# Will this change to a Trainium2 kernel pass its check?

The kernel runs 3 model parts in a row (w2v, aftf, olmo1) on the 8 cores of one Trainium2 chip. It is written with Tile and Bass and kept as a source tree under src/, which a build step joins into one file. The check builds it, runs it in the instruction-level simulator with the race detector on, and compares the outputs with a reference. The source before the change passes.

## The change

~~~diff
--- a/src/aftf/load.py
+++ b/src/aftf/load.py
@@ -3,17 +3,19 @@
 def vectors(K):
     nc, i, s = K.nc, K.ins, K.A["vec2_b"]
     for name, c, n in (("g_a", GA, 8), ("b_a", BA, 8), ("b_q", BQ, 1), ("b_k", BK, 1), ("b_v", BV, 1), ("g_m", GM, 8), ("b_m", BM, 8)):
-        nc.scalar.dma_start(out=s[:, c : c + n], in_=i["aftf_" + name][:].rearrange("(p k) -> p k", k=n))
-    nc.scalar.dma_start(out=s[:, BUP : BUP + 4], in_=i["aftf_b_mup"][:].rearrange("(j p) -> p j", p=128), allow_slow_non_contiguous=True)
-    nc.gpsimd.tensor_copy(K.A["vec2"][:, 0:39], s[:, 0:39])
-    nc.scalar.dma_start(out=K.A["bkrow"][:, :], in_=i["aftf_b_k"][:].unsqueeze(0))
+        nc.sync.dma_start(out=s[:, c : c + n], in_=i["aftf_" + name][:].rearrange("(p k) -> p k", k=n))
+    nc.sync.dma_start(out=s[:, BUP : BUP + 4], in_=i["aftf_b_mup"][:].rearrange("(j p) -> p j", p=128), allow_slow_non_contiguous=True)
+    nc.sync.dma_start(out=K.A["bkrow"][:, :], in_=i["aftf_b_k"][:].unsqueeze(0))
+def cast(K):
+    K.nc.gpsimd.tensor_copy(K.A["vec2"][:, 0:39], K.A["vec2_b"][:, 0:39])
 def biases(K):
     nc, i = K.nc, K.ins
-    nc.scalar.dma_start(out=K.A["bo2"][:, :], in_=i["aftf_b_o"][:].unsqueeze(0).broadcast_to([64, 1024]))
-    nc.scalar.dma_start(out=K.A["bd2"][:, :], in_=i["aftf_b_mdown"][:].unsqueeze(0).broadcast_to([64, 1024]))
+    nc.sync.dma_start(out=K.A["bo2"][:, :], in_=i["aftf_b_o"][:].unsqueeze(0).broadcast_to([64, 1024]))
+    nc.sync.dma_start(out=K.A["bd2"][:, :], in_=i["aftf_b_mdown"][:].unsqueeze(0).broadcast_to([64, 1024]))
+def positions(K):
+    return [blocked(K, "pos", "aftf_pos")]
 def early(K):
     return [
-        blocked(K, "pos", "aftf_pos"),
         *(folded(K, f"w{n}2", "aftf_w_" + n) for n in "kvq"),
         folded(K, "wup2", "aftf_w_mup"),
         blocked(K, "wdn2", "aftf_w_mdown"),
--- a/src/aftf/mix.py
+++ b/src/aftf/mix.py
@@ -1,4 +1,5 @@
 from src.aftf.config import BQ, BV
+from src.aftf.near import columns
 from src.common.section import section
 from src.common.types import ACTF, ALU, AX
 def project(K, s, bank, w, bias_row=None):
@@ -21,8 +22,7 @@
     nc = K.nc
     s.pe.wait(ready)
     for r in range(4):
-        cols = slice(128 * r, 512)
-        step = nc.tensor.matmul(K.A.bank(bank)[:, cols], lhsT=src[:, r, :], rhs=K.A["nearT"][:, r, cols], start=r == 0, stop=r == 3, skip_group_check=True)
+        step = nc.tensor.matmul(K.A.bank(bank)[:, 128 * r : 512], lhsT=src[:, r, :], rhs=K.A["nearT"][:, columns(r)], start=r == 0, stop=r == 3, skip_group_check=True)
     return s.pe.tick(step)
 def run(K):
     nc, a = K.nc, K.A
--- a/src/aftf/near.py
+++ b/src/aftf/near.py
@@ -1,5 +1,8 @@
 from src.common.section import section
 from src.common.types import ACTF, ALU, AX
+def columns(r):
+    start = (0, 512, 896, 1152)[r]
+    return slice(start, start + 512 - 128 * r)
 def run(K):
     nc, a = K.nc, K.A
     pos, nearT, m = a["pos"], a["nearT"], a["negmax"]
@@ -18,7 +21,7 @@
             for t in range(r, 4):
                 step = nc.tensor.transpose(ps[:, 128 * t : 128 * t + 128], pos[:, t, 128 * r : 128 * r + 128], a["ident"][:, :])
             s.dve.wait(s.pe.tick(step))
-            emptied.append(s.dve.tick(nc.vector.tensor_copy(nearT[:, r, 128 * r : 512], ps[:, 128 * r : 512])))
+            emptied.append(s.dve.tick(nc.vector.tensor_copy(nearT[:, columns(r)], ps[:, 128 * r : 512])))
         s.last(s.pe, pos, a["ident"])
         s.last(s.act, m)
         s.last(s.dve, nearT, a.pair[2])
--- a/src/aftf/plan.py
+++ b/src/aftf/plan.py
@@ -2,7 +2,7 @@
 KB = 1024
 PLAN = {
     "pos": (42 * KB, (128, 4, 512), BF16, 0, 9),
-    "nearT": (16 * KB, (128, 4, 512), BF16, 6, 10),
+    "nearT": (156 * KB + 256, (128, 1280), BF16, 0, 10),
     "wq2": (22 * KB, (128, 8, 128), BF16, 0, 10),
     "wk2": (24 * KB, (128, 8, 128), BF16, 0, 10),
     "wv2": (20 * KB, (128, 8, 128), BF16, 0, 10),
@@ -10,7 +10,7 @@
     "wdn2": (34 * KB, (128, 4, 1024), BF16, 0, 14),
     "wo2": (70 * KB, (128, 8, 1024), BF16, 8, 12),
     "x1_s": (123 * KB + 512, (128, 8, 64), BF16, 8, 10),
-    "x1_d": (135 * KB, (128, 8, 512), BF16, 0, 10),
+    "x1_d": (135 * KB, (128, 8, 512), BF16, 7, 10),
     "heT": (62 * KB, (128, 512), BF16, 10, 10),
     "hvT": (63 * KB, (128, 512), BF16, 10, 10),
     "sig": (64 * KB, (128, 512), BF16, 10, 10),
@@ -30,9 +30,9 @@
     "bo2": (199 * KB, (64, 1024), BF16, 5, 8),
     "bd2": (201 * KB, (64, 1024), BF16, 5, 15),
     "vec2": (197 * KB + 160, (128, 40), F32, 0, 15),
-    "vec2_b": (198 * KB, (128, 40), BF16, 0, 5),
+    "vec2_b": (198 * KB, (128, 40), BF16, 0, 7),
     "stg2": (197 * KB + 512, (128, 3, 16), F32, 4, 15),
-    "negmax": (198 * KB + 512, (128, 8), F32, 5, 10),
+    "negmax": (198 * KB + 512, (128, 8), F32, 0, 10),
     "bkrow": (198 * KB + 128, (1, 128), BF16, 0, 10),
 }
 
--- a/src/common/arena.py
+++ b/src/common/arena.py
@@ -17,7 +17,7 @@
         check(plan)
         base = nc.lookup_mloc(slab).addr
         self.t = {n: nc.alloc_sbuf_tensor_at(n, list(s), t, offset=base + o) for n, (o, s, t, _, _) in plan.items()}
-        for name, shape in (("y0_root", [1280, 1024]), ("y1_root", [512, 1024]), ("y2_root", [256, 2048])):
+        for name, shape in (("y0_root", [1280, 1024]), ("y1_root", [512, 1024]), ("y2_root0", [128, 2048]), ("y2_root1", [128, 2048])):
             self.t[name] = nc.dram_tensor(name, shape, BF16)
         self.pair = [nc.alloc_psum_tensor(f"pair{i}", [128, 2, 512], F32) for i in range(PAIRS)]
     def __getitem__(self, name):
--- a/src/common/project.py
+++ b/src/common/project.py
@@ -1,16 +1,22 @@
 from src.common import norms
 from src.common.section import section
 from src.common.types import ALU
-def run(K, p):
-    nc, a = K.nc, K.A
-    mix, w, x, z, T = a[p.mix], a[p.w], a[p.x], a[p.z], p.T
-    sc = a[p.scratch][0:T, p.row, :]
+def matmuls(K, p):
+    nc, a, T = K.nc, K.A, p.T
+    mix, w = a[p.mix], a[p.w]
     with section(K, "project_" + p.x) as s:
         for half in range(2):
+            for r in range(8):
+                cols = slice(512 * half, 512 * half + 512)
+                mm = nc.tensor.matmul(a.bank(p.bank + half)[0:T, :], lhsT=mix[:, r, :], rhs=w[:, r, cols], start=r == 0, stop=r == 7)
+            s.pe.tick(mm)
+        s.last(s.pe, mix, w, a.pair[p.bank // 2])
+def norm(K, p):
+    nc, a, T = K.nc, K.A, p.T
+    x, z, sc = a[p.x], a[p.z], a[p.scratch][0:T, p.row, :]
+    with section(K, "norm_" + p.x) as s:
+        for half in range(2):
             ps, cols = a.bank(p.bank + half), slice(512 * half, 512 * half + 512)
-            for r in range(8):
-                mm = nc.tensor.matmul(ps[0:T, :], lhsT=mix[:, r, :], rhs=w[:, r, cols], start=r == 0, stop=r == 7)
-            s.dve.wait(s.pe.tick(mm))
             s.dve.wait(s.dve.tick(nc.vector.tensor_tensor(out=x[:, cols], in0=x[:, cols], in1=ps[0:T, :], op=ALU.add)))
             ready = s.dve.tick(nc.vector.bn_stats(out=sc[:, 2 + 6 * half : 8 + 6 * half], in_=x[:, cols]))
         ready = norms.rstd(s, nc, sc, p.eps, a["power"][0:T, 0:1], norms.mean_var(s, nc, sc, ready))
@@ -18,7 +24,6 @@
         ready = s.dve.tick(norms.normalize(nc, z[0:T, :], x[:, :], sc))
         s.pool.wait(ready)
         s.pool.tick(nc.gpsimd.tensor_tensor(out=x[:, :], in0=x[:, :], in1=a[p.after][0:T, :], op=ALU.add))
-        s.last(s.pe, mix, w)
         s.last(s.dve, z, a.pair[p.bank // 2])
         s.last(s.pool, x, a[p.scratch], a["power"], a[p.after])
 def columns(K, p):
--- a/src/common/stores.py
+++ b/src/common/stores.py
@@ -5,8 +5,8 @@
         return [(rows(dst, first, step, 32 * rank, 32), src[32 * h : 32 * h + 32, :]) for h, (first, step) in enumerate(stripes)]
     exchange.to_root(K, dst, parts)
 def send_columns(K, dst, src):
-    exchange.to_root(K, dst, lambda rank: [(dst[:, 256 * rank : 256 * rank + 256].rearrange("(i p) n -> p i n", i=2), src[:, :, :])])
-def store(K, out, src):
+    exchange.to_root(K, dst, lambda rank: [(dst[:, 256 * rank : 256 * rank + 256], src[:, :])])
+def store(K, out, src, row=0):
     with K.tc.If(K.rank == 0):
-        K.nc.sync.dma_start(out=K.outs[out][:, :], in_=src[:, :])
+        K.nc.sync.dma_start(out=K.outs[out][row : row + src.shape[0], :], in_=src[:, :])
 
--- a/src/olmo1/down.py
+++ b/src/olmo1/down.py
@@ -5,23 +5,19 @@
     nc.gpsimd.memset(f[:, :], 0.0)
     nc.gpsimd.affine_select(out=f[:, :], in_=f[:, :], pattern=[[-1, 224]], compare_op=ALU.not_equal, fill=1.0, base=96, channel_multiplier=1)
     nc.gpsimd.tensor_copy(b[:, :], f[:, :])
-def run(K):
+def run(K, i):
     nc, a = K.nc, K.A
-    sel, res, y, dn = a["sel"], a["res3"], a["y3"], [a[f"dn{q}"] for q in range(4)]
-    with section(K, "down_olmo1") as s:
-        hid = [a[f"hid3_d{q}"] for q in range(4)]
-        out = [a.bank(4 + 2 * i)[:, 0:256] for i in range(2)]
-        for i in range(2):
-            for r in range(4):
-                nc.tensor.matmul(out[i], lhsT=sel[:, 96 - 32 * r : 224 - 32 * r], rhs=res[:, 4 * i + r, :], start=r == 0, stop=False)
+    sel, res, y, out = a["sel"], a["res3"], a[f"y3_{i}"], a.bank(4 + 2 * i)[:, 0:256]
+    with section(K, f"down_olmo1_{i}") as s:
+        for r in range(4):
+            nc.tensor.matmul(out, lhsT=sel[:, 96 - 32 * r : 224 - 32 * r], rhs=res[:, 4 * i + r, :], start=r == 0, stop=False)
         for j in range(8):
-            for i in range(2):
-                for r in range(8):
-                    c = 256 * (j % 2) + 128 * i
-                    step = nc.tensor.matmul(out[i], lhsT=hid[j // 2][:, r, c : c + 128], rhs=dn[j // 2][:, r, j % 2, :], start=False, stop=j == 7 and r == 7)
-                if j == 7:
-                    s.dve.wait(s.pe.tick(step))
-                    s.dve.tick(nc.vector.tensor_copy(y[:, i, :], out[i]))
-        s.last(s.pe, *hid, sel, res, *dn)
-        s.last(s.dve, y, a.pair[2], a.pair[3])
+            hid, dn, c = a[f"hid3_d{j // 2}"], a[f"dn{j // 2}"], 256 * (j % 2) + 128 * i
+            for r in range(8):
+                step = nc.tensor.matmul(out, lhsT=hid[:, r, c : c + 128], rhs=dn[:, r, j % 2, :], start=False, stop=j == 7 and r == 7)
+            s.last(s.pe, hid, dn)
+        s.dve.wait(s.pe.tick(step))
+        s.dve.tick(nc.vector.tensor_copy(y[:, :], out))
+        s.last(s.pe, sel, res)
+        s.last(s.dve, y, a.pair[2 + i])
 
--- a/src/olmo1/load.py
+++ b/src/olmo1/load.py
@@ -1,7 +1,8 @@
 def vectors(K):
     nc, s = K.nc, K.A["vec3_b"]
-    nc.scalar.dma_start(out=s[:, :].rearrange("p (h k) -> p h k", h=2), in_=K.ins["olmo1_g_m"][:].rearrange("(h p k) -> p h k", h=2, k=8))
-    nc.gpsimd.tensor_copy(K.A["vec3"][:, :], s[:, :])
+    nc.sync.dma_start(out=s[:, :].rearrange("p (h k) -> p h k", h=2), in_=K.ins["olmo1_g_m"][:].rearrange("(h p k) -> p h k", h=2, k=8))
+def cast(K):
+    K.nc.gpsimd.tensor_copy(K.A["vec3"][:, :], K.A["vec3_b"][:, :])
 def gate_up(K, q):
     c, loads = slice(256 * q, 256 * q + 256), []
     for w, src in (("gate", "w_gate"), ("upw", "w_up")):
--- a/src/olmo1/plan.py
+++ b/src/olmo1/plan.py
@@ -3,19 +3,19 @@
 GATE_AT = (0, 46, 86, 70)
 DOWN_AT = (26, 34, 181, 143)
 PLAN = {
-    **{f"gate{i}": (GATE_AT[i] * KB, (128, 2, 8, 256), BF16, (8, 9, 12, 13)[i], 16) for i in range(4)},
-    **{f"upw{i}": (GATE_AT[i] * KB + 8 * KB, (128, 2, 8, 256), BF16, (8, 9, 12, 13)[i], 16) for i in range(4)},
+    **{f"gate{i}": (GATE_AT[i] * KB, (128, 2, 8, 256), BF16, (2, 2, 12, 13)[i], 16) for i in range(4)},
+    **{f"upw{i}": (GATE_AT[i] * KB + 8 * KB, (128, 2, 8, 256), BF16, (2, 2, 12, 13)[i], 16) for i in range(4)},
     **{f"dn{i}": (DOWN_AT[i] * KB, (128, 8, 2, 256), BF16, (15, 15, 14, 14)[i], 17) for i in range(4)},
     "z3_s": (67 * KB, (128, 16, 32), BF16, 15, 16),
     "z3_d": (135 * KB, (128, 8, 512), BF16, 11, 16),
     "sel": (44 * KB, (32, 224), BF16, 14, 17),
     "sel_f": (45 * KB, (32, 224), F32, 14, 14),
     "res3": (20 * KB, (32, 8, 256), BF16, 16, 17),
-    **{f"hid3_s{q}": ((173 + q) * KB, (128, 2, 256), BF16, 16, 17) for q in range(4)},
+    **{f"hid3_s{q}": ((62 + q) * KB, (128, 2, 256), BF16, 16, 17) for q in range(4)},
     **{f"hid3_d{q}": ((102 + 8 * q) * KB, (128, 8, 512), BF16, 16, 17) for q in range(4)},
-    "sg0": (178 * KB, (128, 256), F32, 16, 16),
-    "sg1": (179 * KB, (128, 256), F32, 16, 16),
-    "y3": (177 * KB, (128, 2, 256), BF16, 17, 17),
+    "sg0": (193 * KB, (128, 256), F32, 16, 16),
+    "sg1": (194 * KB, (128, 256), F32, 16, 16),
+    **{f"y3_{i}": (66 * KB + 512 * i, (128, 256), BF16, 17, 17) for i in range(2)},
     "y2c": (16 * KB, (32, 8, 256), BF16, 15, 17),
     "vec3": (197 * KB + 320, (128, 16), F32, 0, 15),
     "vec3_b": (197 * KB + 384, (128, 16), BF16, 0, 5),
--- a/src/schedule.py
+++ b/src/schedule.py
@@ -22,94 +22,104 @@
             stages(K)
 def stages(K):
     a, load_ = K.A, K.stream.issue
-    A, B, (C, D) = GROUP["A"], GROUP["B"], aftf_groups.STRIPES
+    A, B, (C, D), P = GROUP["A"], GROUP["B"], aftf_groups.STRIPES, aftf_groups.PROJECT
     load_(K, "first", load.first(K))
     load.vectors(K)
     load.biases(K)
+    load_(K, "heads", aftf_load.positions(K) + load.heads(K))
     consts.make(K)
-    with exchange.round_of(K, 9, "h0_d0", "h0_d1", "mixA_d", "mixB_d", "hA_d", "hB_d", "pA_d0", "pA_d1", "x1_d"):
+    with exchange.round_of(K, 7, "h0_d0", "h0_d1", "mixA_d", "mixB_d", "hA_d", "pA_d0", "pA_d1"):
         w2v_enter.run(K, 0)
-        load.cast(K)
+        load.cast(K, 0, 16)
         for b in range(2):
             project.columns(K, w2v_enter.COLUMNS[b])
             gather_rows(K, f"h0_d{b}", f"h0_s{b}")
             if b == 0:
                 w2v_enter.run(K, 1)
+        load.cast(K, 16, 39)
         load.residual(K)
+        near.run(K)
         qkv.run(K, 0)
         qkv.run(K, 1, load.second(K) + aftf_load.early(K))
+        aftf_load.vectors(K)
+        olmo1_load.vectors(K)
+        aftf_load.biases(K)
         both = attend.Attend(K, (w2v.A, w2v.B))
         attend.steps(K, both, 12)
         scatter(K, "mixA_d", "mixA_s")
-        aftf_load.vectors(K)
-        olmo1_load.vectors(K)
-        aftf_load.biases(K)
-        attend.steps(K, both, 3)
-        project.run(K, A)
-        attend.steps(K, both, 2)
+        attend.steps(K, both, 4)
+        project.matmuls(K, A)
+        project.norm(K, A)
         project.columns(K, A)
         gather_rows(K, "hA_d", "hA_s")
-        attend.steps(K, both, 4)
-        mlp.run(K, A, range(4))
+        attend.steps(K, both, 5)
+        mlp.run(K, A, range(4), loads=olmo1_load.gate_up(K, 0) + olmo1_load.gate_up(K, 1))
         mlp.run(K, A, downs=range(4), beside=both)
         scatter(K, "pA_d0", "pA_s0")
         mlp.run(K, A, downs=range(4, 8))
         scatter(K, "pA_d1", "pA_s1")
         scatter(K, "mixB_d", "mixB_s")
-        near.run(K)
+        aftf_load.cast(K)
+        olmo1_load.cast(K)
+    with exchange.round_of(K, 5, "x1_d", "hB_d", "mix2_d", "h2_d0", "h2_d1"):
         finish.run(K, A)
         enter.run(K, a["yA"])
-        load_(K, "olmo1_0", olmo1_load.gate_up(K, 0))
-        project.run(K, B)
+        project.matmuls(K, B)
         project.columns(K, aftf_groups.ENTER)
         gather_rows(K, "x1_d", "x1_s")
+        project.norm(K, B)
         project.columns(K, B)
         gather_rows(K, "hB_d", "hB_s")
         load_(K, "aftf_late", aftf_load.late(K))
-    mix.run(K)
-    mlp.run(K, B, range(4), loads=olmo1_load.gate_up(K, 1))
-    with exchange.round_of(K, 11, "y0_root", "mix2_d", "h2_d0", "h2_d1", "p2_0_d0", "p2_0_d1", "p2_1_d0", "p2_1_d1", "pB_d0", "pB_d1", "z3_d"):
+        mix.run(K)
         scatter(K, "mix2_d", "mix2_s")
-        mlp.run(K, B, downs=(0, 1, 2, 3))
-        project.run(K, aftf_groups.PROJECT)
-        mlp.run(K, B, downs=(4, 5))
+        mlp.run(K, B, range(3))
+        project.matmuls(K, P)
+        project.norm(K, P)
+        mlp.run(K, B, (3,))
         for p in (C, D):
             project.columns(K, p)
             gather_rows(K, p.hd, p.h)
-        mlp.run(K, B, downs=(6, 7))
-        mlp.run(K, C, range(4), range(4), loads=olmo1_load.gate_up(K, 2) + olmo1_load.gate_up(K, 3))
+        mlp.run(K, B, downs=(0, 1, 2, 3))
+    with exchange.round_of(K, 8, "y0_root", "p2_0_d0", "p2_0_d1", "p2_1_d0", "p2_1_d1", "pB_d0", "pB_d1", "z3_d"):
+        mlp.run(K, C, range(4), range(4), loads=olmo1_load.gate_up(K, 3))
         scatter(K, "p2_0_d0", "p2_0_s0")
         mlp.run(K, C, downs=range(4, 8))
         scatter(K, "p2_0_d1", "p2_0_s1")
         mlp.run(K, D, range(4))
         finish.run(K, C)
         olmo1_enter.run(K, a["y2"])
-        mlp.run(K, D, downs=range(2))
+        mlp.run(K, B, downs=(4, 5))
         olmo1_enter.columns(K)
         exchange.gather(K, a["z3_d"][:, :, :], a["z3_s"][:, :, :].rearrange("p c t -> p (c t)"))
+        mlp.run(K, B, downs=(6, 7))
         scatter(K, "pB_d0", "pB_s0")
         scatter(K, "pB_d1", "pB_s1")
-        mlp.run(K, D, downs=range(2, 8))
+        mlp.run(K, D, downs=range(8), loads=olmo1_load.gate_up(K, 2))
         scatter(K, "p2_1_d0", "p2_1_s0")
         scatter(K, "p2_1_d1", "p2_1_s1")
         stores.send_stripes(K, a["y0_root"], w2v.A.stripes, a["yA"])
+        gateup.quarter(K, 0)
         finish.run(K, B)
         finish.run(K, D)
-    with exchange.round_of(K, 8, "y0_root", "y1_root", "res3", "hid3_d0", "hid3_d1", "hid3_d2", "hid3_d3", "y2_root"):
+    with exchange.round_of(K, 9, "y0_root", "y1_root", "res3", "hid3_d0", "hid3_d1", "hid3_d2", "hid3_d3", "y2_root0", "y2_root1"):
         scatter(K, "res3", "y2c")
         down.selector(K)
         load_(K, "olmo1_4", olmo1_load.down(K, 0) + olmo1_load.down(K, 1) + olmo1_load.down(K, 2) + olmo1_load.down(K, 3))
         for q in range(4):
-            gateup.quarter(K, q)
+            if q:
+                gateup.quarter(K, q)
             exchange.gather(K, a[f"hid3_d{q}"][:, :, :], a[f"hid3_s{q}"][:, :, :].rearrange("p j t -> p (j t)"))
-            if q == 0:
+            if q == 1:
                 stores.send_stripes(K, a["y0_root"], w2v.B.stripes, a["yB"])
                 stores.send_stripes(K, a["y1_root"], ((0, 1), (256, 1)), a["y2"])
         stores.store(K, 0, a["y0_root"])
         stores.store(K, 1, a["y1_root"])
-        down.run(K)
-        stores.send_columns(K, a["y2_root"], a["y3"])
-    stores.store(K, 2, a["y2_root"])
+        for i in range(2):
+            down.run(K, i)
+            stores.send_columns(K, a[f"y2_root{i}"], a[f"y3_{i}"])
+    for i in range(2):
+        stores.store(K, 2, a[f"y2_root{i}"], 128 * i)
 def gather_rows(K, dst, src):
     exchange.gather(K, K.A[dst][:, :, :], K.A[src][:, :, :].rearrange("p k t -> p (k t)"))
 def scatter(K, dst, src):
--- a/src/w2v/load.py
+++ b/src/w2v/load.py
@@ -13,16 +13,18 @@
         t = K.A[f"x{g.name}b"]
         for h, (start, step) in enumerate(g.stripes):
             out.append((t, t[32 * h : 32 * h + 32, :], rows(x, start, step, K.rank * 32, 32)))
-    return out + [folded(K, f"w{n}1", "w2v_w_" + n) for n in "vkq"]
+    return out
+def heads(K):
+    return [folded(K, f"w{n}1", "w2v_w_" + n) for n in "vkq"]
 def second(K):
     return [blocked(K, "wo1", "w2v_w_o"), folded(K, "wup1", "w2v_w_up"), blocked(K, "wdn1", "w2v_w_down")]
 def vectors(K):
     nc, i, s = K.nc, K.ins, K.A["vec1_b"]
-    for name, c, n in (("g_a", GA, 8), ("b_a", BA, 8), ("b_q", BQ, 1), ("b_k", BK, 1), ("b_v", BV, 1), ("g_m", GM, 8), ("b_m", BM, 8)):
+    for name, c, n in (("g_a", GA, 8), ("b_a", BA, 8), ("b_v", BV, 1), ("b_k", BK, 1), ("b_q", BQ, 1), ("g_m", GM, 8), ("b_m", BM, 8)):
         nc.scalar.dma_start(out=s[:, c : c + n], in_=i["w2v_" + name][:].rearrange("(p k) -> p k", k=n))
     nc.scalar.dma_start(out=s[:, BUP : BUP + 4], in_=i["w2v_b_up"][:].rearrange("(j p) -> p j", p=128), allow_slow_non_contiguous=True)
-def cast(K):
-    K.nc.gpsimd.tensor_copy(K.A["vec1"][:, 0:39], K.A["vec1_b"][:, 0:39])
+def cast(K, c0, c1):
+    K.nc.gpsimd.tensor_copy(K.A["vec1"][:, c0:c1], K.A["vec1_b"][:, c0:c1])
 def biases(K):
     nc, i, a = K.nc, K.ins, K.A
     nc.scalar.dma_start(out=a["bo1"][:, :], in_=i["w2v_b_o"][:].unsqueeze(0).broadcast_to([96, 1024]))
--- a/src/w2v/plan.py
+++ b/src/w2v/plan.py
@@ -1,22 +1,22 @@
 from src.common.types import BF16, F32
 KB = 1024
 PLAN = {
-    **{f"xe{b}": ((155 + 2 * b) * KB, (80, 1024), BF16, 0, 0) for b in range(2)},
-    **{f"h0_s{b}": (159 * KB + 1280 * b, (128, 8, 80), BF16, 0, 1) for b in range(2)},
+    **{f"xe{b}": ((46 + 2 * b) * KB, (80, 1024), BF16, 0, 0) for b in range(2)},
+    **{f"h0_s{b}": (50 * KB + 1280 * b, (128, 8, 80), BF16, 0, 1) for b in range(2)},
     **{f"h0_d{b}": (10 * KB * b, (128, 8, 640), BF16, 0, 1) for b in range(2)},
     "wq1": (121 * KB, (128, 8, 128), BF16, 0, 1),
     "wk1": (123 * KB, (128, 8, 128), BF16, 0, 1),
     "wv1": (125 * KB, (128, 8, 128), BF16, 0, 1),
     "vT": (190 * KB, (128, 640), BF16, 1, 1),
-    "qA": (46 * KB, (128, 512), BF16, 1, 6),
-    "qB": (47 * KB, (128, 768), BF16, 1, 6),
-    "kT": (48 * KB + 512, (128, 1280), BF16, 1, 6),
-    "v": (51 * KB, (128, 10, 128), BF16, 1, 6),
-    "p0": (54 * KB, (128, 640), BF16, 2, 6),
-    "p1": (54 * KB + 1280, (128, 640), BF16, 2, 6),
-    "p2": (54 * KB + 2560, (128, 640), BF16, 2, 6),
-    "p3": (54 * KB + 3840, (128, 640), BF16, 2, 6),
-    **{f"pT{i}": ((0, 181)[i // 2] * KB + 4480 * (i % 2), (128, 5, 448), BF16, 2, 6) for i in range(4)},
+    "qA": (135 * KB, (128, 512), BF16, 1, 6),
+    "qB": (136 * KB, (128, 768), BF16, 1, 6),
+    "kT": (137 * KB + 512, (128, 1280), BF16, 1, 6),
+    "v": (140 * KB, (128, 10, 128), BF16, 1, 6),
+    "p0": (142 * KB + 512, (128, 640), BF16, 2, 6),
+    "p1": (142 * KB + 1792, (128, 640), BF16, 2, 6),
+    "p2": (142 * KB + 3072, (128, 640), BF16, 2, 6),
+    "p3": (142 * KB + 4352, (128, 640), BF16, 2, 6),
+    **{f"pT{i}": ((181 * KB, 147 * KB + 512)[i // 2] + 4480 * (i % 2), (128, 5, 448), BF16, 2, 6) for i in range(4)},
     "wo1": (70 * KB, (128, 8, 1024), BF16, 0, 7),
     "wup1": (86 * KB, (128, 8, 512), BF16, 0, 9),
     "wdn1": (94 * KB, (128, 4, 1024), BF16, 0, 11),
@@ -31,8 +31,8 @@
     "hA_s": (121 * KB, (128, 8, 64), BF16, 4, 6),
     "hB_s": (122 * KB, (128, 8, 96), BF16, 7, 9),
     "hA_d": (127 * KB, (128, 8, 512), BF16, 0, 6),
-    "hB_d": (143 * KB, (128, 8, 768), BF16, 0, 9),
-    "hidA": (155 * KB, (128, 4, 512), BF16, 6, 6),
+    "hB_d": (143 * KB, (128, 8, 768), BF16, 7, 9),
+    "hidA": (159 * KB, (128, 4, 512), BF16, 6, 6),
     "hidB": (159 * KB, (128, 4, 768), BF16, 9, 11),
     **{f"pA_s{h}": (165 * KB + 4096 * h, (128, 8, 256), BF16, 6, 8) for h in range(2)},
     **{f"pA_d{h}": (173 * KB + 4096 * h, (128, 8, 256), BF16, 0, 8) for h in range(2)},
@@ -40,7 +40,7 @@
     **{f"pB_d{h}": (143 * KB + 6144 * h, (128, 8, 384), BF16, 11, 13) for h in range(2)},
     "yA": (193 * KB, (64, 1024), BF16, 8, 10),
     "yB": (195 * KB, (96, 1024), BF16, 13, 14),
-    "vec1_b": (199 * KB, (128, 40), BF16, 0, 0),
+    "vec1_b": (199 * KB, (128, 40), BF16, 0, 1),
     "vec1": (197 * KB, (128, 40), F32, 0, 13),
     "bo1": (66 * KB, (96, 1024), BF16, 0, 1),
     "bd1": (68 * KB, (96, 1024), BF16, 0, 13),
~~~

## Review

The change moves whole tiles in the plans and adds loads to load_ and mlp.run in src/schedule.py. Which lines of src/common define issue, loads= and the section helper, so that the guards of the moved tiles can be traced?

~~~text
$ grep -rnE 'def |loads|stream|class ' src/common
src/common/section.py:3:def whole(t):
src/common/section.py:5:class Clock:
src/common/section.py:6:    def __init__(self, section, engine, sem):
src/common/section.py:8:    def tick(self, step):
src/common/section.py:12:    def wait(self, *marks):
src/common/section.py:17:class Section:
src/common/section.py:18:    def __init__(self, nc, sems, done):
src/common/section.py:19:        self.done, self.at_end, self.loads = done, {}, {}
src/common/section.py:23:    def free(self, mark, *tensors):
src/common/section.py:25:    def last(self, clock, *tensors):
src/common/section.py:28:    def close(self):
src/common/section.py:35:def section(K, name):
src/common/arena.py:4:def width(shape, dtype):
src/common/arena.py:9:def check(plan):
src/common/arena.py:15:class Arena:
src/common/arena.py:16:    def __init__(self, nc, slab, plan):
src/common/arena.py:23:    def __getitem__(self, name):
src/common/arena.py:25:    def bank(self, i):
src/common/arena.py:27:    def half(self, i):
src/common/stream.py:3:class Stream:
src/common/stream.py:4:    def __init__(self, tc):
src/common/stream.py:7:    def put(self, K, s, loads, *marks):
src/common/stream.py:9:        for tensor, dst, src in loads:
src/common/stream.py:11:            n = s.loads.get(sem.num, 0)
src/common/stream.py:14:            s.loads[sem.num] = n + 16
src/common/stream.py:18:    def issue(self, K, name, loads):
src/common/stream.py:20:            self.put(K, s, loads)
src/common/stream.py:21:def folded(K, name, src, k=8):
src/common/stream.py:24:def blocked(K, name, src):
src/common/mlp.py:3:def chunks(T):
src/common/mlp.py:6:class Banks:
src/common/mlp.py:7:    def __init__(self, K, s):
src/common/mlp.py:9:    def take(self, n):
src/common/mlp.py:13:    def give(self, mark):
src/common/mlp.py:16:def up(K, s, p, banks, tiles):
src/common/mlp.py:31:def down(K, s, p, banks, tiles):
src/common/mlp.py:47:def run(K, p, ups=(), downs=(), beside=None, loads=()):
src/common/mlp.py:56:                    K.stream.put(K, s, loads, (s.pe, 1))
src/common/project.py:4:def run(K, p):
src/common/project.py:24:def columns(K, p):
(62 lines in all)
~~~

The grep showed Stream.put and issue at src/common/stream.py:7-20, the loads argument at src/common/mlp.py:47-56 and Section at src/common/section.py:17-35. How does mlp.run place the loads it takes, and which instructions and marks does put wait on, now that mlp.run for group A also loads gate0 and gate1?

~~~text
$ cat -n src/common/mlp.py | sed -n '1,75p'
1	from src.common.section import section
2	from src.common.types import ACTF
3	def chunks(T):
4	    n = 8 if 8 * T <= 512 else 4
5	    return [(r, n) for r in range(0, 8, n)]
6	class Banks:
7	    def __init__(self, K, s):
8	        self.K, self.s, self.i, self.emptied = K, s, 0, []
9	    def take(self, n):
10	        self.s.pe.wait(*self.emptied[-2:-1] if self.i > 1 else ())
11	        self.i += 1
12	        return self.K.A.bank(6 + (self.i - 1) % 2)[:, 0:n]
13	    def give(self, mark):
14	        self.emptied.append(mark)
15	        return mark
16	def up(K, s, p, banks, tiles):
17	    nc, a, T = K.nc, K.A, p.T
18	    h, w, hid = a[p.hd], a[p.wup], a[p.hid]
19	    for j in tiles:
20	        for r0, nr in chunks(T):
21	            ps = banks.take(nr * T)
22	            for k in range(8):
23	                cols = h[:, r0 : r0 + nr, T * k : T * k + T]
24	                mm = nc.tensor.matmul(ps, lhsT=w[:, k, 128 * j : 128 * j + 128], rhs=cols, start=k == 0, stop=k == 7)
25	            s.act.wait(s.pe.tick(mm))
26	            b, out = a[p.vec][:, p.bup + j : p.bup + j + 1], hid[:, j, r0 * T : r0 * T + nr * T]
27	            s.last(s.pe, h, w)
28	            s.last(s.act, hid, a[p.vec], a.pair[3])
29	            banks.give(s.act.tick(nc.scalar.activation(out=out, in_=ps, func=ACTF.Gelu_apprx_tanh, bias=b)))
30	            yield
31	def down(K, s, p, banks, tiles):
32	    nc, a, T = K.nc, K.A, p.T
33	    w, hid = a[p.wdn], a[p.hid]
34	    s.pe.wait(*banks.emptied[-1:])
35	    for j in tiles:
36	        for r0, nr in chunks(T):
37	            ps = banks.take(nr * T)
38	            for k in range(4):
39	                mm = nc.tensor.matmul(ps, lhsT=w[:, k, 128 * j : 128 * j + 128], rhs=hid[:, k, r0 * T : r0 * T + nr * T], start=k == 0, stop=k == 3)
40	            e, copy = ((s.dve, nc.vector.tensor_copy), (s.act, nc.scalar.copy))[banks.i % 2]
41	            e.wait(s.pe.tick(mm))
42	            out = a[f"{p.ps}{j // 4}"]
43	            s.last(s.pe, w, hid)
44	            s.last(e, out, a.pair[3])
45	            banks.give(e.tick(copy(out[:, r0 : r0 + nr, T * (j % 4) : T * (j % 4) + T], ps.rearrange("p (s t) -> p s t", t=T))))
46	            yield
47	def run(K, p, ups=(), downs=(), beside=None, loads=()):
48	    a = K.A
49	    with section(K, f"mlp_{p.hid}_{len(ups)}{len(downs)}") as s:
50	        banks = Banks(K, s)
51	        if beside:
52	            beside.into(s)
53	        for other, steps in ((None, up(K, s, p, banks, ups)), (beside, down(K, s, p, banks, downs))):
54	            for _ in steps:
55	                if banks.i == 1:
56	                    K.stream.put(K, s, loads, (s.pe, 1))
57	                if other:
58	                    other.step()
~~~

Lines 54-56 of mlp.py put the loads once, after the first bank is taken, waiting on the mark (s.pe, 1), in the up loop or, without ups, in the down loop. What engine and semaphore does put use, and what does issue wait for, when schedule.py adds loads there?

~~~text
$ cat -n src/common/stream.py | sed -n '1,40p'
1	from src.common.section import section, whole
2	RING = 4
3	class Stream:
4	    def __init__(self, tc):
5	        self.ring = [tc.alloc_semaphore(f"load{i}") for i in range(RING)]
6	        self.turn = 0
7	    def put(self, K, s, loads, *marks):
8	        s.sp.wait(*marks)
9	        for tensor, dst, src in loads:
10	            sem = self.ring[self.turn % RING]
11	            n = s.loads.get(sem.num, 0)
12	            if self.turn >= RING:
13	                K.nc.sync.wait_ge(sem, n)
14	            s.loads[sem.num] = n + 16
15	            K.nc.sync.dma_start(out=dst, in_=src).then_inc(sem, 16)
16	            s.done.setdefault((sem, n + 16), []).append(whole(tensor))
17	            self.turn += 1
18	    def issue(self, K, name, loads):
19	        with section(K, "load_" + name) as s:
20	            self.put(K, s, loads)
21	def folded(K, name, src, k=8):
22	    t = K.A[name]
23	    return t, whole(t), K.ins[src][:, :].rearrange("(p k) n -> p k n", k=k)
24	def blocked(K, name, src):
25	    t = K.A[name]
26	    return t, whole(t), K.ins[src][:, :].rearrange("(k p) n -> p k n", p=128)
~~~

The hunks of schedule.py move many sections and tiles, and section.py:3-35 was listed as the home of Section, Clock and free. What does a section do at entry and close with its semaphores, its loads and the last marks of each tile?

~~~text
$ cat -n src/common/section.py | sed -n '1,60p'
1	from contextlib import contextmanager
2	ENGINES = ("tensor", "scalar", "vector", "gpsimd")
3	def whole(t):
4	    return t[tuple(slice(None) for _ in t.shape)]
5	class Clock:
6	    def __init__(self, section, engine, sem):
7	        self.section, self.engine, self.sem, self.n, self.seen = section, engine, sem, 0, {}
8	    def tick(self, step):
9	        step.then_inc(self.sem, 1)
10	        self.n += 1
11	        return self, self.n
12	    def wait(self, *marks):
13	        for clock, n in marks:
14	            if clock.section is self.section and self.seen.get(clock, 0) < n:
15	                self.seen[clock] = n
16	                self.engine.wait_ge(clock.sem, n)
17	class Section:
18	    def __init__(self, nc, sems, done):
19	        self.done, self.at_end, self.loads = done, {}, {}
20	        self.sp = Clock(self, nc.sync, None)
21	        self.clocks = [Clock(self, getattr(nc, e), sem) for e, sem in zip(ENGINES, sems)]
22	        self.pe, self.act, self.dve, self.pool = self.clocks
23	    def free(self, mark, *tensors):
24	        self.done.setdefault((mark[0].sem, mark[1]), []).extend(map(whole, tensors))
25	    def last(self, clock, *tensors):
26	        for t in tensors:
27	            self.at_end[clock, t.name] = t
28	    def close(self):
29	        for (clock, _), t in self.at_end.items():
30	            self.free((clock, clock.n), t)
31	        for c in self.clocks:
32	            if c.n:
33	                self.done.setdefault((c.sem, c.n), [])
34	@contextmanager
35	def section(K, name):
36	    done = {}
37	    with K.nc.named_scope(name), K.tc.tile_critical(name=name, done=done):
38	        s = Section(K.nc, K.sems, done)
39	        yield s
40	        s.close()
~~~

stream.py:7-17 issues loads from sync on four ring semaphores counted per section, and section.py:37 hands the done dictionary to tile_critical, while line 38 gives the shared K.sems to Section. Where in the library is tile_critical and its done handled, so that the waits and clears between sections are known?

~~~text
$ grep -rnE 'tile_critical|def .*critical|done' lib/concourse
(library or docs, not printed)
~~~

The grep pointed to tile_critical at lib/concourse/tile_rust.pyi:849, unread here. Hazards to close from the diff: early mix2_d and h2_d in the second round, projection banks between project.matmuls and project.norm, gate0 and gate1 over older tiles, sg0 and sg1 over yA, and the sync ring. What lies where and until when in the aftf plan?

~~~text
$ cat -n src/aftf/plan.py | sed -n '1,40p'
1	from src.common.types import BF16, F32
2	KB = 1024
3	PLAN = {
4	    "pos": (42 * KB, (128, 4, 512), BF16, 0, 9),
5	    "nearT": (16 * KB, (128, 4, 512), BF16, 6, 10),
6	    "wq2": (22 * KB, (128, 8, 128), BF16, 0, 10),
7	    "wk2": (24 * KB, (128, 8, 128), BF16, 0, 10),
8	    "wv2": (20 * KB, (128, 8, 128), BF16, 0, 10),
9	    "wup2": (26 * KB, (128, 8, 512), BF16, 0, 14),
10	    "wdn2": (34 * KB, (128, 4, 1024), BF16, 0, 14),
11	    "wo2": (70 * KB, (128, 8, 1024), BF16, 8, 12),
12	    "x1_s": (123 * KB + 512, (128, 8, 64), BF16, 8, 10),
13	    "x1_d": (135 * KB, (128, 8, 512), BF16, 0, 10),
14	    "heT": (62 * KB, (128, 512), BF16, 10, 10),
15	    "hvT": (63 * KB, (128, 512), BF16, 10, 10),
16	    "sig": (64 * KB, (128, 512), BF16, 10, 10),
17	    "heN": (65 * KB, (128, 4, 128), BF16, 10, 10),
18	    "hvN": (66 * KB, (128, 4, 128), BF16, 10, 10),
19	    "rden": (114 * KB, (128, 512), F32, 10, 10),
20	    "mix2_s": (119 * KB, (128, 8, 64), BF16, 10, 12),
21	    "mix2_d": (120 * KB, (128, 8, 64), BF16, 10, 12),
22	    "xC": (110 * KB, (64, 1024), F32, 8, 15),
23	    "zg2": (205 * KB, (64, 1024), BF16, 8, 15),
24	    **{f"h2_s{h}": (124 * KB + 512 + 512 * h, (128, 8, 32), BF16, 12, 14) for h in range(2)},
25	    **{f"h2_d{h}": ((127 + 4 * h) * KB, (128, 8, 256), BF16, 10, 14) for h in range(2)},
26	    **{f"hid2_{h}": ((155 + 2 * h) * KB, (128, 4, 256), BF16, 14, 14) for h in range(2)},
27	    **{f"p2_{h}_s{j}": ((165 + 4 * h + 2 * j) * KB, (128, 8, 128), BF16, 14, 15) for h in range(2) for j in range(2)},
28	    **{f"p2_{h}_d{j}": ((173 + 4 * h + 2 * j) * KB, (128, 8, 128), BF16, 10, 15) for h in range(2) for j in range(2)},
29	    "y2": (42 * KB, (64, 1024), BF16, 15, 17),
30	    "bo2": (199 * KB, (64, 1024), BF16, 5, 8),
31	    "bd2": (201 * KB, (64, 1024), BF16, 5, 15),
32	    "vec2": (197 * KB + 160, (128, 40), F32, 0, 15),
33	    "vec2_b": (198 * KB, (128, 40), BF16, 0, 5),
34	    "stg2": (197 * KB + 512, (128, 3, 16), F32, 4, 15),
35	    "negmax": (198 * KB + 512, (128, 8), F32, 5, 10),
36	    "bkrow": (198 * KB + 128, (1, 128), BF16, 0, 10),
37	}
~~~

The new rounds of schedule.py rest on exchange.round_of, gather and to_root, whose file the diff does not change. Which lines of src name a bank or a pair?

~~~text
$ grep -rnE 'bank=|, bank|\.bank\(|\.pair\[|BANK' src
src/olmo1/down.py:13:        out = [a.bank(4 + 2 * i)[:, 0:256] for i in range(2)]
src/olmo1/down.py:26:        s.last(s.dve, y, a.pair[2], a.pair[3])
src/olmo1/gateup.py:9:            ps, sg = a.pair[(2 * q + j) % 4], a[f"sg{j}"]
src/olmo1/gateup.py:20:            s.free(done, a.pair[(2 * q + j) % 4], sg)
src/olmo1/enter.py:31:        s.free((s.dve, 1), z3, a.pair[1])
src/common/arena.py:26:        return self.pair[i // 2][:, i % 2, :]
src/common/arena.py:28:        return self.pair[i // 2][:, i % 2, :].bitcast(BF16)
src/common/mlp.py:12:        return self.K.A.bank(6 + (self.i - 1) % 2)[:, 0:n]
src/common/mlp.py:16:def up(K, s, p, banks, tiles):
src/common/mlp.py:28:            s.last(s.act, hid, a[p.vec], a.pair[3])
src/common/mlp.py:31:def down(K, s, p, banks, tiles):
src/common/mlp.py:44:            s.last(e, out, a.pair[3])
src/common/mlp.py:53:        for other, steps in ((None, up(K, s, p, banks, ups)), (beside, down(K, s, p, banks, downs))):
src/common/project.py:10:            ps, cols = a.bank(p.bank + half), slice(512 * half, 512 * half + 512)
src/common/project.py:22:        s.last(s.dve, z, a.pair[p.bank // 2])
src/common/project.py:37:        s.last(s.dve, h, vec, a.pair[p.bank // 2 + 1])
src/common/finish.py:8:            ps, cols = a.bank(p.bank + half), slice(512 * half, 512 * half + 512)
src/common/finish.py:16:        s.last(s.dve, x, y, a.pair[p.bank // 2])
src/aftf/mix.py:4:def project(K, s, bank, w, bias_row=None):
src/aftf/mix.py:7:    ps = a.bank(bank)
src/aftf/mix.py:20:def weigh(K, s, bank, src, ready):
src/aftf/mix.py:25:        step = nc.tensor.matmul(K.A.bank(bank)[:, cols], lhsT=src[:, r, :], rhs=K.A["nearT"][:, r, cols], start=r == 0, stop=r == 3, skip_group_check=True)
src/aftf/mix.py:46:        part = s.dve.tick(nc.vector.reciprocal(rden[:, :], a.bank(4)))
src/aftf/mix.py:48:        part = s.dve.tick(nc.vector.tensor_tensor(out=rden[:, :], in0=rden[:, :], in1=a.bank(5), op=ALU.mult))
src/aftf/mix.py:56:        s.last(s.dve, heT, hvT, sig, heN, hvN, rden, a["mix2_s"], vec, m, *a.pair[0:3])
src/aftf/mix.py:57:        s.last(s.act, heT, sig, vec, m, a.pair[1])
src/aftf/groups.py:3:ENTER = SimpleNamespace(T=MINE, at=0, z="zg2", h="x1_s", vec="vec2", gain=GA, bias=BA, bank=0)
src/aftf/groups.py:4:PROJECT = SimpleNamespace(T=MINE, mix="mix2_d", w="wo2", x="xC", z="zg2", scratch="stg2", row=1, eps=EPS, after="bd2", bank=0)
src/aftf/groups.py:7:        T=32, at=32 * h, z="zg2", h=f"h2_s{h}", vec="vec2", gain=GM, bias=BM, bank=2 * h, hd=f"h2_d{h}", wup="wup2", hid=f"hid2_{h}", bup=BUP,
src/aftf/near.py:24:        s.last(s.dve, nearT, a.pair[2])
src/w2v/groups.py:4:def names(g, bank):
src/w2v/groups.py:8:        after="bd1", bank=bank, hd=f"h{n}_d", wup="wup1", hid="hid" + n, bup=BUP, wdn="wdn1", ps=f"p{n}_s", pd=f"p{n}_d", y="y" + n, at=0,
src/w2v/enter.py:6:COLUMNS = [SimpleNamespace(T=80, at=0, z=f"xe{b}", h=f"h0_s{b}", vec="vec1", gain=GA, bias=BA, bank=2 * b) for b in range(2)]
src/w2v/attend.py:39:    q, kT, pair, p, att = a["q" + g.name], a["kT"], a.pair[i % 2], a[f"p{i % 4}"], a["att1"]
src/w2v/attend.py:62:def flip(K, s, i, ready, bank_free):
src/w2v/attend.py:67:    s.last(s.pe, p, K.A["ident"], K.A.pair[2])
src/w2v/attend.py:78:        s.last(clock, pT, a.pair[2])
src/w2v/attend.py:80:def mix(K, s, g, b, ready, bank_free):
src/w2v/attend.py:82:    out, mixed = a.bank(5)[:, 0:n], a[f"mix{g.name}_s"]
src/w2v/attend.py:92:    s.last(s.dve, mixed, a.pair[2])
(49 lines in all)
~~~

The bank grep showed columns ending on a.pair[p.bank // 2 + 1] at src/common/project.py:37, ENTER with bank 0 at src/aftf/groups.py:3, and names(g, bank) at src/w2v/groups.py:4. Which banks do groups A and B take?

~~~text
$ cat -n src/w2v/groups.py | sed -n '1,20p'
1	from types import SimpleNamespace
2	from src.w2v.config import A, B, EPS
3	from src.w2v.load import BM, BUP, GM
4	def names(g, bank):
5	    n = g.name
6	    return SimpleNamespace(
7	        T=g.mine, mix=f"mix{n}_d", w="wo1", x="x" + n, z="zg", h=f"h{n}_s", scratch="stg1", row="AB".index(n), vec="vec1", gain=GM, bias=BM, eps=EPS,
8	        after="bd1", bank=bank, hd=f"h{n}_d", wup="wup1", hid="hid" + n, bup=BUP, wdn="wdn1", ps=f"p{n}_s", pd=f"p{n}_d", y="y" + n, at=0,
9	    )
10	GROUP = {"A": names(A, 0), "B": names(B, 0)}
~~~

mix2_d at 120 KB is in the second round while mixB_d is read; where do mixB_d, hB_s, the x and y tiles and the p tiles lie in the w2v plan?

~~~text
$ cat -n src/w2v/plan.py | sed -n '18,60p'
18	    "p3": (54 * KB + 3840, (128, 640), BF16, 2, 6),
19	    **{f"pT{i}": ((0, 181)[i // 2] * KB + 4480 * (i % 2), (128, 5, 448), BF16, 2, 6) for i in range(4)},
20	    "wo1": (70 * KB, (128, 8, 1024), BF16, 0, 7),
21	    "wup1": (86 * KB, (128, 8, 512), BF16, 0, 9),
22	    "wdn1": (94 * KB, (128, 4, 1024), BF16, 0, 11),
23	    "xA": (102 * KB, (64, 1024), F32, 0, 8),
24	    "xB": (106 * KB, (96, 1024), F32, 0, 13),
25	    "xAb": (110 * KB, (64, 1024), BF16, 0, 1),
26	    "xBb": (112 * KB, (96, 1024), BF16, 0, 1),
27	    "mixA_s": (114 * KB, (128, 8, 64), BF16, 2, 4),
28	    "mixA_d": (115 * KB, (128, 8, 64), BF16, 0, 4),
29	    "mixB_s": (116 * KB, (128, 8, 96), BF16, 3, 7),
30	    "mixB_d": (117 * KB + 512, (128, 8, 96), BF16, 0, 7),
31	    "hA_s": (121 * KB, (128, 8, 64), BF16, 4, 6),
32	    "hB_s": (122 * KB, (128, 8, 96), BF16, 7, 9),
33	    "hA_d": (127 * KB, (128, 8, 512), BF16, 0, 6),
34	    "hB_d": (143 * KB, (128, 8, 768), BF16, 0, 9),
35	    "hidA": (155 * KB, (128, 4, 512), BF16, 6, 6),
36	    "hidB": (159 * KB, (128, 4, 768), BF16, 9, 11),
37	    **{f"pA_s{h}": (165 * KB + 4096 * h, (128, 8, 256), BF16, 6, 8) for h in range(2)},
38	    **{f"pA_d{h}": (173 * KB + 4096 * h, (128, 8, 256), BF16, 0, 8) for h in range(2)},
39	    **{f"pB_s{h}": (181 * KB + 6144 * h, (128, 8, 384), BF16, 11, 13) for h in range(2)},
40	    **{f"pB_d{h}": (143 * KB + 6144 * h, (128, 8, 384), BF16, 11, 13) for h in range(2)},
41	    "yA": (193 * KB, (64, 1024), BF16, 8, 10),
42	    "yB": (195 * KB, (96, 1024), BF16, 13, 14),
43	    "vec1_b": (199 * KB, (128, 40), BF16, 0, 0),
44	    "vec1": (197 * KB, (128, 40), F32, 0, 13),
45	    "bo1": (66 * KB, (96, 1024), BF16, 0, 1),
46	    "bd1": (68 * KB, (96, 1024), BF16, 0, 13),
47	    "st1": (62 * KB + 512, (128, 2, 16), F32, 0, 1),
48	    "stg1": (197 * KB + 768, (128, 2, 16), F32, 4, 13),
49	    "att1": (63 * KB, (128, 20, 4), F32, 2, 6),
50	    "zg": (64 * KB, (96, 1024), BF16, 4, 7),
51	}
~~~

Round lists and to_root of schedule.py and stores.py lead to exchange. What does the exchange file do at the opening of a round, per send and at its end, and which semaphores does it use?

~~~text
$ grep -rnE . src/common/exchange.py
1:from contextlib import contextmanager
2:from concourse import mybir
3:from concourse.replica_groups import get_cc_xor_peer_info
4:from src.common.section import whole
5:from src.common.types import CORES, GROUPS
6:@contextmanager
7:def round_of(K, transfers, *filled):
8:    outs = [whole(K.A[n]) for n in filled]
9:    with K.tc.collective(replica_groups=GROUPS, shared_outs=outs, sems=transfers) as cc:
10:        K.round = (cc, iter(cc.sems))
11:        yield
12:        assert next(K.round[1], None) is None, "the round has transfers left"
13:def send(K, dst, src, **how):
14:    cc, sems = K.round
15:    arrived = next(sems)
16:    with K.nc.named_scope("send_" + src.tensor.name):
17:        inc = cc.remote_dma_broadcast_einops(dst, src, remote_sem=arrived, **how)
18:        cc.wait_inc(arrived, inc, acquire=[dst])
19:def gather(K, dst, src):
20:    send(K, dst, src, repeat="R p c -> S p R c")
21:def scatter(K, dst, src):
22:    send(K, dst, src, rearrange="R p S c -> S p R c")
23:def to_root(K, dst, parts):
24:    cc, sems = K.round
25:    arrived = next(sems)
26:    for place, src in parts(0):
27:        K.nc.gpsimd.dma_start(out=place, in_=src)
28:    for arm in K.tc.SwitchCoreId([mybir.EngineType.Pool], n=128):
29:        rank = arm.logical % CORES
30:        if rank:
31:            peer = get_cc_xor_peer_info(arm.logical, rank)
32:            for place, src in parts(rank):
33:                cc.remote_dma(place, src, remote_sem=arrived, pid=peer.peer_pid, routing_id=peer.peer_routing_id, dma_engine_mask=peer.peer_dma_mask)
34:        else:
35:            masks = [get_cc_xor_peer_info(arm.logical + r, r).peer_dma_mask for r in range(1, CORES)]
36:            cc.wait_entry_barrier(synchronizes=[whole(dst)])
37:            cc.wait_inc(arrived, len(parts(0)) * sum(m.bit_count() for m in masks), acquire=[whole(dst)])
~~~

The exchange lines showed tc.collective with shared_outs and a semaphore per transfer; the plan lines put mixB_d at 117.5 KB, clear of mix2_d at 120 KB. GROUP gives both A and B bank 0. The diff splits attend into 12, 4 and 5 steps around project.matmuls(K, A): which pairs can a step leave filled at step 16?

~~~text
$ cat -n src/w2v/attend.py | sed -n '36,115p'
36	def weigh(K, s, unit, i, pair_free, p_free):
37	    nc, a = K.nc, K.A
38	    g, b, e, q0, _ = unit
39	    q, kT, pair, p, att = a["q" + g.name], a["kT"], a.pair[i % 2], a[f"p{i % 4}"], a["att1"]
40	    st = att[:, i, :]
41	    s.pe.wait(*pair_free)
42	    for half in range(2):
43	        c = BLOCK * b + 320 * half
44	        for e1 in (0, 1) if e is None else (e,):
45	            rows = slice(64 * e1, 64 * e1 + 64)
46	            out, cols = (pair[rows, half, 0:320], slice(q0, q0 + 64)) if e is None else (pair[:, half, 0:320], slice(q0, q0 + 128))
47	            step = nc.tensor.matmul(out, lhsT=q[rows, cols], rhs=kT[rows, c : c + 320], start=True, stop=True)
48	    s.dve.wait(s.pe.tick(step))
49	    top = s.dve.tick(nc.vector.tensor_reduce(out=st[:, 0:1], in_=pair[:, :, 0:320], axis=AX.XY, op=ALU.max, negate=True))
50	    s.act.wait(top, *p_free)
51	    out = p[:, :].rearrange("p (h c) -> p h c", h=2)
52	    s.last(s.pe, q, kT)
53	    s.last(s.act, pair, att, p)
54	    return s.act.tick(nc.scalar.activation(out=out, in_=pair[:, :, 0:320], func=ACTF.Exp, bias=st[:, 0:1], scale=1.0, accum_out=st[:, 1:2]))
55	def scale(K, s, i, ready):
56	    nc, p, att = K.nc, K.A[f"p{i % 4}"], K.A["att1"]
57	    st = att[:, i, :]
58	    s.dve.wait(ready)
59	    s.dve.wait(s.dve.tick(nc.vector.reciprocal(st[:, 2:3], st[:, 1:2])))
60	    s.last(s.dve, p, att)
61	    return s.dve.tick(nc.vector.tensor_scalar(out=p[:, :], in0=p[:, :], scalar1=st[:, 2:3], scalar2=None, op0=ALU.mult))
62	def flip(K, s, i, ready, bank_free):
63	    nc, p, ps = K.nc, K.A[f"p{i % 4}"], K.A.half(4)
64	    s.pe.wait(ready, *bank_free)
65	    for r in range(5):
66	        step = nc.tensor.transpose(ps[:, 128 * r : 128 * r + 128], p[:, 128 * r : 128 * r + 128], K.A["ident"][:, :])
67	    s.last(s.pe, p, K.A["ident"], K.A.pair[2])
68	    return s.pe.tick(step)
69	def copy(K, s, unit, i, ready):
70	    nc, a = K.nc, K.A
71	    _, b, e, _, c = unit
72	    cols = a.half(4)[:, 0:640].rearrange("p (r t) -> p r t", r=5)
73	    clock, put = (s.dve, nc.vector.tensor_copy) if i % 4 == 3 else (s.act, nc.scalar.copy)
74	    clock.wait(ready)
75	    for e1 in (0, 1) if e is None else (e,):
76	        pT, n = a[f"pT{2 * b + e1}"], 64 if e is None else 128
77	        step = put(pT[:, :, c : c + n], cols[:, :, 64 * e1 : 64 * e1 + 64] if e is None else cols)
78	        s.last(clock, pT, a.pair[2])
79	    return clock.tick(step)
80	def mix(K, s, g, b, ready, bank_free):
81	    nc, a, n = K.nc, K.A, g.spans[b][1]
82	    out, mixed = a.bank(5)[:, 0:n], a[f"mix{g.name}_s"]
83	    s.pe.wait(*ready, *bank_free)
84	    for r in range(5):
85	        for e in range(2):
86	            rows, pT = slice(64 * e, 64 * e + 64), a[f"pT{2 * b + e}"]
87	            step = nc.tensor.matmul(out[rows, :], lhsT=a["v"][:, 5 * b + r, rows], rhs=pT[:, r, 0:n], start=r == 0, stop=r == 4)
88	            s.last(s.pe, pT, a["v"])
89	    s.dve.wait(s.pe.tick(step))
90	    for c, h, s0, ns in pieces(g, b):
91	        step = nc.vector.tensor_copy(mixed[:, s0 : s0 + ns, 32 * h : 32 * h + 32], out[:, c : c + 32 * ns].rearrange("p (s i) -> p s i", i=32))
92	    s.last(s.dve, mixed, a.pair[2])
93	    return s.dve.tick(step)
94	def steps(K, attend, n):
95	    with section(K, f"attend{attend.i}") as s:
96	        attend.into(s)
97	        for _ in range(n):
98	            attend.step()
~~~

Lines 36-60 showed weigh emptying its score pair into p within one section, so the score pairs are consumed; the listing ends at line 98, and lines 1-35 stay unread. sg0 at 193 KB now overwrites yA after send_stripes, and loads run inside sections. What does tile_rust.pyi say of remote_dma sources and of waits at a critical body?

~~~text
$ grep -rnE '(remote_dma|src|source|send).*(read|reuse|free|overw|sent|wait)|critical.*(engine|wait|order|clear|enter|body|first)|local_sem|# .*done' lib/concourse/tile_rust.pyi
(library or docs, not printed)
~~~

The last grep gave no line that settles when a remote_dma source may be overwritten, nor the entry waits of a critical body; both stay open, as do project.columns above its line 37 and gateup.quarter. Every overlap worked from the printed plans and the order in schedule.py came out disjoint or later in program order. Does the check pass the changed kernel?

## Verdict

1. The change regroups rounds, moves tiles, splits project and down, and loads gate0 and gate1 earlier.
2. Round two opens x1_d (135 KB), hB_d (143), mix2_d (120) and h2_d (127-135). Attend's qA to p3, pT2 and pT3 lie at 135-156.25 KB, pT0 and pT1 at 181-189.75 KB, and attend precedes that round; hA_d (127-135) is read before it. mixB_d ends at 119 KB, so its later read is clear.
3. nearT covers 156.25-158.75 KB: pT3 ends at 156.25, hidA starts at 159, and hid2 at 155 comes after mix.
4. Between project.matmuls(B) in pair 0 (groups.py:10) and project.norm, ENTER columns ends on pair 1 (project.py:37, groups.py:3). The columns body was unread, so this likely holds.
5. attend.weigh empties its pair by Exp in the same section (lines 36-54); 12+4+5 equals the old 12+3+2+4.
6. Loads: mlp.py:54-56 puts them after the first PE tick, also in a down-only run; stream.py:11-15 waits for the earlier load of a ring semaphore. gate2 and upw2 (86-102 KB) follow B's last downs on wdn1; gate3 and upw3 (70-86) follow wo2's read; gate0 and gate1 follow the reads of h0_d and xe.
7. Transfers match counts: 7, 5, 8, 9.
8. Open and weightiest: sg0 and sg1 (193-195 KB) overwrite yA after its remote_dma send. Source tracking was unread; Tile likely orders it, as with data dependencies between sections. The kernel likely passes.

Forecast: passes.

## The check

~~~text
tile_stack_w2v_aftf_olmo1.py: 35 modules, 1055 lines
Relative error of output 0 in the simulator: 3.563e-03
Relative error of output 1 in the simulator: 4.766e-03
Relative error of output 2 in the simulator: 5.773e-03
1 passed
~~~

## What the pass rests on

The check passed: output errors 3.563e-03, 4.766e-03 and 5.773e-03. The split of project leaves the pair's PE end named by s.last in project.matmuls in place of the old s.dve.wait. What does the stub at tile_rust.pyi:849 say happens to a tensor that done does not name?

~~~text
$ cat -n lib/concourse/tile_rust.pyi | sed -n '845,905p'
(library or docs, not printed)
~~~

The stub lines gave only the signature of tile_critical and nothing on a tensor missing from done; that question stays open. The docs directory has pages on Tile. Which of its lines describe done= and the engines and tensors a critical body orders at its end?

~~~text
$ grep -rnE 'done ?=|tile_critical' docs
(library or docs, not printed)
~~~

tile_critical may also be documented in the Python layer of the library. Which lines of lib/concourse/tile.py describe done= and what happens to tensors it leaves out?

~~~text
$ grep -rnE 'done|tile_critical' lib/concourse/tile.py
(library or docs, not printed)
~~~

The docs grep pointed to lines 135-160 of programming-models/02-tile.md, where line 160 speaks of tensors that done= leaves out; tile.py showed no line on them. What is kept or waited when the pair is left out, and what counts as finished when a tensor sits under several keys?

~~~text
$ cat -n docs/trainium-docs/programming-models/02-tile.md | sed -n '118,164p'
(library or docs, not printed)
~~~

Page 02-tile.md answered both: the drains remain, and a warning is given, when a tensor is left out that the context writes or alloc_sbuf_tensor_at placed; accesses to one that was hand-placed, or that the body writes, are held until everything earlier is over; and a tile listed under more than one key counts as finished once each of the values has come. So dropping the pair would likely be masked. If the pair is listed as finished at PE count 1 rather than 2, does norm read bank 1 unordered?

In project.matmuls, s.last lists a.pair[p.bank // 2] under the final PE count of 2, one tick per half. Since the split, project.norm has no s.dve.wait on PE; the DVE add waits through that listed value. With the pair listed at count 1, DVE waits for the first half alone where norm directly follows matmuls, as for group A, so its add on bank p.bank + 1 is unordered there with the eight matmuls of the second half. The race detector should report the PE write against the DVE read in project.norm.

~~~diff
--- a/src/common/project.py
+++ b/src/common/project.py
@@ -10,7 +10,8 @@
                 cols = slice(512 * half, 512 * half + 512)
                 mm = nc.tensor.matmul(a.bank(p.bank + half)[0:T, :], lhsT=mix[:, r, :], rhs=w[:, r, cols], start=r == 0, stop=r == 7)
             s.pe.tick(mm)
-        s.last(s.pe, mix, w, a.pair[p.bank // 2])
+        s.last(s.pe, mix, w)
+        s.free((s.pe, 1), a.pair[p.bank // 2])
 def norm(K, p):
     nc, a, T = K.nc, K.A, p.T
     x, z, sc = a[p.x], a[p.z], a[p.scratch][0:T, p.row, :]
~~~

Data race: the build should succeed, and the simulator likely raises RaceCondition on pair0 between the second-half matmuls of project.matmuls on PE and the DVE tensor_tensor of project.norm, first for group A.

~~~text
tile_stack_w2v_aftf_olmo1.py: 35 modules, 1056 lines
E   concourse.bass_interp.WorkerRaceCondition: Worker process crashed during simulation: 2 (exit code 1), 3 (exit code 1), 4 (exit code 1), 5 (exit code 1), 7 (exit code 1), 8 (exit code 1)
E   Worker 2 raised bass_rust.PsumBankConflict: PSUM bank conflict (core 1): DVE READ(pair0) and the earlier PE WRITE(pair0) both use PSUM bank 1, partitions 0-31, and nothing orders them: the earlier instruction is PE instruction #271 and engine DVE is only synchronized with PE instructions through #263. Two engines may not access one 2048-byte PSUM bank within the same 32-partition quadrant at the same time, reads included and whether or not their bytes overlap (here partitions 0-63 on PE and 0-63 on DVE): the bank is one single-ported RAM per partition and the hardware does not arbitrate. On trn2 the NEFF runs to completion and NRT reports TRAINIUM_NC_ERROR_TYPE_PSUM_COLLISION (NRT_EXEC_COMPLETED_WITH_ERR, code 1004), a colliding read can return corrupted data and a colliding Activation or DVE write is mostly dropped; measured for every pairing of a PE write, an Activation read or write and a DVE read or write in one block, clean across quadrants and across banks. Order the two with a semaphore wait, or put them on different banks. (neuron-cc's scheduler fences such pairs, in a pa
E   Prior Instruction I-951 :  PE Matmult out=[dt.float32@pair0_set+512:[[1024, 64], [1, 512]]] in=[dt.bfloat16@timed_kernel/wo1_120_set+7680:[[8192, 128], [1, 512]], dt.bfloat16@timed_kernel/mixA_d_128_set+448:[[512, 128], [1, 64]]] start_tensor_calc=False stop_tensor_calc=True tile_size=(128, 64) tile_position=(0, 0)  update:S[steps_tensor]++1 layer=timed_kernel/project_xA
E   Current Instruction I-960 : DVE TensorTensor out=[dt.float32@timed_kernel/xA_123_set+512:[[1024, 64], [1, 512]]] in=[dt.float32@timed_kernel/xA_123_set+512:[[1024, 64], [1, 512]], dt.float32@pair0_set+512:[[1024, 64], [1, 512]]] op=AluOpType.add  update:S[steps_vector]++1 layer=timed_kernel/norm_xA
E   Prior WRITE AP: PhysicalAccessPattern(ap=[[1024, 64], [1, 512]], offset=512, dtype=dt.float32, dynamic_ap_info=None, memref='pair0', memsetref='pair0_set', shape_register=None, bass_ap=None)
E   Current READ AP: PhysicalAccessPattern(ap=[[1024, 64], [1, 512]], offset=512, dtype=dt.float32, dynamic_ap_info=None, memref='pair0', memsetref='pair0_set', shape_register=None, bass_ap=None)
E   Prior Instruction Traceback:
E     File "test_sim_stack_w2v_aftf_olmo1.py", line 1161, in test_tile_stack_w2v_aftf_olmo1
E       _rtest()
E     File "test_sim_stack_w2v_aftf_olmo1.py", line 867, in test_tile_stack_w2v_aftf_olmo1
E       _ret = tile_stack_w2v_aftf_olmo1_kernel(tc, ins, outs)
E     File "src/main.py:6, in tile_stack_w2v_aftf_olmo1_kernel
E       schedule__run(tc, ins, outs)
E     File "src/schedule.py:22, in schedule__run
E       schedule__stages(K)
E     File "src/schedule.py:51, in schedule__stages
E       common_project__matmuls(K, A)
E     File "src/common/project.py:11, in common_project__matmuls
E       mm = nc.tensor.matmul(a.bank(p.bank + half)[0:T, :], lhsT=mix[:, r, :], rhs=w[:, r, cols], start=r == 0, stop=r == 7)
E   Current Instruction Traceback:
E     File "test_sim_stack_w2v_aftf_olmo1.py", line 1161, in test_tile_stack_w2v_aftf_olmo1
E       _rtest()
E     File "test_sim_stack_w2v_aftf_olmo1.py", line 867, in test_tile_stack_w2v_aftf_olmo1
E       _ret = tile_stack_w2v_aftf_olmo1_kernel(tc, ins, outs)
E     File "src/main.py:6, in tile_stack_w2v_aftf_olmo1_kernel
E       schedule__run(tc, ins, outs)
E     File "src/schedule.py:22, in schedule__run
E       schedule__stages(K)
E     File "src/schedule.py:52, in schedule__stages
E       common_project__norm(K, A)
E     File "src/common/project.py:21, in common_project__norm
E       s.dve.wait(s.dve.tick(nc.vector.tensor_tensor(out=x[:, cols], in0=x[:, cols], in1=ps[0:T, :], op=common_types__ALU.add)))
E   (The other workers' errors are in this exception's `raised`, and on stderr.)
1 failed
~~~

## Why

The change splits run in src/common/project.py into matmuls and norm, which removes the in-section s.dve.wait on PE. In its place s.last in matmuls lists a.pair[p.bank // 2] under the final PE count, two. With the pair listed at count 1 instead, the check failed: the DVE add in norm_xA read pair0, bank 1, unordered after a second-half matmul of project_xA. That run isolates this count alone; the moved tiles, rounds and loads, including sg0 and sg1 over yA, were not isolated.

The try's forecast named RaceCondition; worker 2 raised PsumBankConflict, under WorkerRaceCondition.

Here the projection's DVE add held where its half's last matmul was ordered before it, by a wait inside the section before the change and by the listed final count after it, and failed where the pair was listed at the first half's count.

Read before the verdict: src/common/mlp.py:1-75, src/common/stream.py:1-40, src/common/section.py:1-60, src/aftf/plan.py:1-40, src/w2v/groups.py:1-20, src/w2v/plan.py:18-60, src/w2v/attend.py:36-115.
